# Will this change to a Trainium2 kernel pass its check?

The kernel runs 3 model parts in a row (cnx2, whispe, mpt1b) on the 8 cores of one Trainium2 chip. It is written with Tile and Bass and kept as a source tree under src/, which a build step joins into one file. The check builds it, runs it in the instruction-level simulator with the race detector on, and compares the outputs with a reference. The source before the change passes.

## The change

~~~diff
--- a/src/common/root.py
+++ b/src/common/root.py
@@ -24,8 +24,9 @@
                 cc.remote_dma(places[rank, h], src[starts[h]:starts[h] + 16 * tiles, :], remote_sem=sem, pid=to.peer_pid, routing_id=to.peer_routing_id, dma_engine_mask=few(to.peer_dma_mask, engines))
             if rank == 0:
                 cc.wait_inc(sem, 16 * engines, acquire=[buf[:, :]])
-    def store(self, name, out):
+    def store(self, name, out, after):
         first, tiles, _ = PARTS[name]
+        self.g.nc.sync.keepalive_nop([self.g.nc.sync.lower_ap(after[:])])
         for arm in self.g.tc.SwitchCoreId([mybir.EngineType.SP], n=128):
             if arm.logical % 8 == 0:
                 self.g.nc.sync.dma_start(out=out[first:first + 128 * tiles, :], in_=self.bufs[name][:, :])
--- a/src/mpt1b/plan.py
+++ b/src/mpt1b/plan.py
@@ -10,9 +10,9 @@
     "z3": ("s1", 0, [128, 512], BF),
     "h3a": ("s1", 1024, [128, 4, 64], BF), "h3b": ("s1", 1536, [128, 4, 64], BF),
     "qT3": ("s1", 3072, [128, 128], BF), "prod3": ("s1", 3328, [128, 128], F32), "vT3": ("s1", 3840, [128, 128], F32),
-    "S3": ("s1", 4352, [128, 128], F32), "T3": ("s1", 4864, [128, 129], F32), "P3": ("s1", 5408, [128, 128], BF),
-    "D3": ("s1", 5920, [128, 128], BF), "mix3": ("s1", 6176, [128, 128], BF), "pT3": ("s1", 11584, [128, 2, 64, 2], BF),
-    "o3": ("s1", 6432, [128, 128], BF), "y1r": ("s1", 6944, [128, 1024], BF), "y2": ("s1", 8992, [128, 1024], BF),
+    "S3": ("s1", 4352, [128, 128], F32), "T3": ("wb", 0, [128, 129], F32), "P3": ("wb", 544, [128, 128], BF),
+    "D3": ("wb", 800, [128, 128], BF), "mix3": ("wb", 1056, [128, 128], BF), "pT3": ("s1", 11584, [128, 2, 64, 2], BF),
+    "o3": ("wb", 1312, [128, 128], BF), "y1r": ("wb", 2048, [128, 1024], BF), "y2": ("s1", 8992, [128, 1024], BF),
     "rows3": ("const", 7424, [16, 128], BF), "mxT": ("s1", 11520, [128, 1], F32), "smT": ("s1", 11552, [128, 1], F32),
 }
 ARRIVALS = ("rmix3", "ry2")
--- a/src/schedule.py
+++ b/src/schedule.py
@@ -49,19 +49,18 @@
         fold(g, s)
         columns(g, s, t["rows2"], config2.N_COLS, b[0], t["cols2"])
     st.issue("load.residual", load1.residual(g), queue=g.nc.scalar)
-    st.issue("load.K0", g.K[:4] + load2.qkv_weights(g))
+    st.issue("load.K0", g.K[:4] + load2.qkv_weights(g), after=[t["h12"]])
     consts.selections(g.nc, t, L)
     qkv3.slope_bias(g)
     with L.section("cnx2.up") as s:
         mix3.clear_weights(g, s)
         grn.sizes(g, s, b[7], up(g, s))
     grn.send(g)
-    st.issue("load.wq", g.w3[:1] + g.K[4:7] + g.wo2)
+    st.issue("load.wq", g.w3[:1] + g.K[4:7])
     with L.section("cnx2.gap2") as s:
-        flip(g, s, 0)
-        flip(g, s, 1)
+        for c in range(3):
+            flip(g, s, c)
         columns(g, s, t["rows3"], 16, b[1], t["cols3"])
-        warm(g, s, 4, b[7], t["wdn1"])
     for c in range(3):
         with L.section(f"cnx2.down{c}") as s:
             ready = None
@@ -70,6 +69,7 @@
                 act_table(g, ACT.Exp)
             down1.down(g, s, c, ready)
         down1.send(g, c)
+    st.issue("load.K7", [g.K[7], (t["wo2a"], g.wo2[0][1][:2])], sent=[t["yp12"]])
     with L.section("cnx2.owned") as s:
         down1.down(g, s, 3, only=0)
         m = merge(g, s, False, b[6])
@@ -86,11 +86,10 @@
         g.ex.gather(t["yA"][:, h, :], t["y0"][64 * h:64 * h + 16, :], "R i c -> S (R i) c")
     with L.section("whispe.gap") as s:
         down1.down(g, s, 3, only=1, ring="down1 rest")
-        for c in range(2, 7):
+        for c in range(3, 8):
             flip(g, s, c)
         fold3(g, s, "q")
-    down1.send(g, 3)
-    st.issue("load.o2", g.mlp2, sent=[t["hs2b"]])
+    st.issue("load.o2", [(t["wo2a"], g.wo2[0][1][2:]), g.wo2[1]], sent=[t["hs2b"]])
     a = g.attention = Attention(g)
     with L.section("whispe.first") as s:
         m_q, m_k, m_v = qkv(g, s)
@@ -106,7 +105,7 @@
         a.keep(s, 0)
     a.send_first()
     g.root.collect("y0", t["y0"], 4)
-    st.issue("load.w3", g.w3[1:2] + g.K[7:] + g.V[:7] + g.w3[2:], after=[t["rmixA"]])
+    st.issue("load.w3", g.mlp2 + g.w3[1:2], after=[t["rmixA"]])
 def first_rows(g):
     t, b, st, L, a = g.t, g.banks, g.stream, g.lanes, g.attention
     with L.section("whispe.attend") as s:
@@ -172,17 +171,15 @@
     with L.section("whispe.normB") as s:
         m = oproj(g, s, False, b[4])
         m, _ = pair_norm(g, s, "_B", b[4][:], t["zB"], b[4], config2.EPS, [m], keep=t["x2B"])
-        merge(g, s, True, b[7])
         to_mlp = t["zB"], pair_blocks, (b[5], b[6]), [((t["hsBa"], t["hsBb"]), t["cols2"], config2.COL_GM, config2.COL_BM)], ([m], [m])
         to_channels(g, s, *to_mlp, chunks=(0,))
     with L.section("whispe.normB2") as s:
         to_channels(g, s, *to_mlp, chunks=(1,))
     for c in "ab":
         g.ex.gather(t["hm" + c][:], t["hsB" + c][:], "R p k c -> S p R k c")
-    with L.section("mpt1b.gap") as s:
-        act_table(g, ACT.Exp)
-        flip(g, s, 7, ring="late", dve_too=False)
-    st.issue("load.V", g.V[7:] + load3.out_weights(g), after=[t["hmb"]])
+    down1.send(g, 3)
+    act_table(g, ACT.Exp)
+    st.issue("load.V", g.w3[2:] + g.V + load3.out_weights(g), sent=[t["hsBb"]])
 def next_token(g):
     t, b, L = g.t, g.banks, g.lanes
     with L.section("mpt1b.queries") as s:
@@ -190,7 +187,6 @@
         m, _ = pair_norm(g, s, "_3", t["y1A"][:], t["z3"], t["y1A"], config3.EPS, [m])
         m = qkv3.channels(g, s, b[1:3], [m])
         qkv3.queries(g, s, b[0], m)
-    g.root.collect("y0B", t["y0B"], 4)
     with L.section("mpt1b.scores") as s:
         m_w = fold3(g, s, "v")
         m = scores(g, s, b[1], b[2])
@@ -204,11 +200,11 @@
         with L.section(f"whispe.down{c}") as s:
             mlp.down(g, s, c)
         mlp.send(g, c)
-    for n in ("y0", "y0B"):
-        g.root.store(n, g.outs[0])
     with L.section("mpt1b.mix") as s:
+        merge(g, s, True, b[7])
         mix3.mix(g, s, b[0], b[2], b[6], m)
     mix3.send(g)
+    g.root.collect("y0B", t["y0B"], 4)
 def end(g):
     t, b, L = g.t, g.banks, g.lanes
     with L.section("mpt1b.residual") as s:
@@ -220,6 +216,8 @@
     with L.section("mpt1b.project") as s:
         out3.project(g, s, b[0])
     out3.send(g)
+    for n in ("y0", "y0B"):
+        g.root.store(n, g.outs[0], t["y11"])
     for c in range(2):
         g.root.store_gathered(f"y1{c}", g.outs[1])
     with L.section("mpt1b.finish") as s:
~~~

## Review

The diff moves T3, P3, D3, mix3, o3 and y1r in src/mpt1b/plan.py from pool s1 to pool wb, and it delays weight loads, a merge and sends. Starting from that hunk: which offsets do the moved tiles take in wb, and what do the remaining lines of that plan say about pools and aliases?

~~~text
$ cat -n src/mpt1b/plan.py | sed -n '1,60p'
1	from src.common.consts import BF, F32
2	from src.mpt1b.config import CHUNKS, PER
3	PLAN = {
4	    **{f"K{c}": ("ks", 4096 * c, [128, PER, 2, 128], BF) for c in range(CHUNKS)},
5	    **{f"V{c}": ("ks", 4096 * c, [128, PER, 2, 128], BF) for c in range(CHUNKS)},
6	    **{f"KT{c}": ("kt", 4096 * c, [128, PER, 2, 2, 64], BF) for c in range(CHUNKS)},
7	    "wq3": ("wa", 0, [128, 16, 256], BF), "wk3": ("wa", 8192, [128, 16, 256], BF), "wv3": ("d", 0, [128, 16, 256], BF),
8	    "wo3": ("yr", 0, [128, 16, 2, 128], BF),
9	    "rmix3": ("h1", 8192, [128, 8, 128], BF), "ry2": ("hd", 0, [128, 8, 128], BF),
10	    "z3": ("s1", 0, [128, 512], BF),
11	    "h3a": ("s1", 1024, [128, 4, 64], BF), "h3b": ("s1", 1536, [128, 4, 64], BF),
12	    "qT3": ("s1", 3072, [128, 128], BF), "prod3": ("s1", 3328, [128, 128], F32), "vT3": ("s1", 3840, [128, 128], F32),
13	    "S3": ("s1", 4352, [128, 128], F32), "T3": ("s1", 4864, [128, 129], F32), "P3": ("s1", 5408, [128, 128], BF),
14	    "D3": ("s1", 5920, [128, 128], BF), "mix3": ("s1", 6176, [128, 128], BF), "pT3": ("s1", 11584, [128, 2, 64, 2], BF),
15	    "o3": ("s1", 6432, [128, 128], BF), "y1r": ("s1", 6944, [128, 1024], BF), "y2": ("s1", 8992, [128, 1024], BF),
16	    "rows3": ("const", 7424, [16, 128], BF), "mxT": ("s1", 11520, [128, 1], F32), "smT": ("s1", 11552, [128, 1], F32),
17	}
18	ARRIVALS = ("rmix3", "ry2")
~~~

The hunk's lines show T3 at wb 0, P3 at 544, D3 at 800, mix3 at 1056, o3 at 1312 and y1r at 2048 to 4096 (1024 columns of 2 bytes). Which other tiles lie in wb and in the pools that the K, V and wo3 loads use, and which merge tiles lie where?

~~~text
$ grep -rnE '\(?"(wb|wa|ks|d|yr|h1|hd|kt|s1)", ?[0-9 *a-z+]+|"(wb|ks)"' src
src/mpt1b/plan.py:4:    **{f"K{c}": ("ks", 4096 * c, [128, PER, 2, 128], BF) for c in range(CHUNKS)},
src/mpt1b/plan.py:5:    **{f"V{c}": ("ks", 4096 * c, [128, PER, 2, 128], BF) for c in range(CHUNKS)},
src/mpt1b/plan.py:6:    **{f"KT{c}": ("kt", 4096 * c, [128, PER, 2, 2, 64], BF) for c in range(CHUNKS)},
src/mpt1b/plan.py:7:    "wq3": ("wa", 0, [128, 16, 256], BF), "wk3": ("wa", 8192, [128, 16, 256], BF), "wv3": ("d", 0, [128, 16, 256], BF),
src/mpt1b/plan.py:8:    "wo3": ("yr", 0, [128, 16, 2, 128], BF),
src/mpt1b/plan.py:9:    "rmix3": ("h1", 8192, [128, 8, 128], BF), "ry2": ("hd", 0, [128, 8, 128], BF),
src/mpt1b/plan.py:10:    "z3": ("s1", 0, [128, 512], BF),
src/mpt1b/plan.py:11:    "h3a": ("s1", 1024, [128, 4, 64], BF), "h3b": ("s1", 1536, [128, 4, 64], BF),
src/mpt1b/plan.py:12:    "qT3": ("s1", 3072, [128, 128], BF), "prod3": ("s1", 3328, [128, 128], F32), "vT3": ("s1", 3840, [128, 128], F32),
src/mpt1b/plan.py:13:    "S3": ("s1", 4352, [128, 128], F32), "T3": ("s1", 4864, [128, 129], F32), "P3": ("s1", 5408, [128, 128], BF),
src/mpt1b/plan.py:14:    "D3": ("s1", 5920, [128, 128], BF), "mix3": ("s1", 6176, [128, 128], BF), "pT3": ("s1", 11584, [128, 2, 64, 2], BF),
src/mpt1b/plan.py:15:    "o3": ("s1", 6432, [128, 128], BF), "y1r": ("s1", 6944, [128, 1024], BF), "y2": ("s1", 8992, [128, 1024], BF),
src/mpt1b/plan.py:16:    "rows3": ("const", 7424, [16, 128], BF), "mxT": ("s1", 11520, [128, 1], F32), "smT": ("s1", 11552, [128, 1], F32),
src/cnx2/plan.py:4:    "wup1a": ("wa", 0, [128, 4, 512], BF), "wup1b": ("wa", 4096, [128, 4, 512], BF), "wdn1": ("wa", 8192, [128, 4, 1024], BF),
src/cnx2/plan.py:5:    "xw": ("hd", 0, [124, 1024], BF), "hid1": ("hd", 2048, [128, 4, 768], BF),
src/cnx2/plan.py:6:    "diag": ("d", 0, [128, 56, 128], BF),
src/cnx2/plan.py:7:    **{f"{n}1{c}": (region, 2048 * tiles[0], [128, len(tiles), 1024], BF) for n, region in (("yp", "d"), ("yr", "yr")) for c, tiles in enumerate(CHUNKS)},
src/cnx2/plan.py:8:    **{f"h1{c}": ("h1", 4096 * c, [128, 8, 8, ROWS], BF) for c in range(OWN // ROWS)},
src/cnx2/plan.py:9:    "xT0": ("s1", 0, [128, 4, 102], BF), "xT1": ("s1", 832, [128, 4, 102], BF), "z1": ("s1", 1664, [96, 1024], BF),
src/cnx2/plan.py:10:    "hs1": ("s1", 3712, [128, OWN // ROWS, 8, ROWS], BF),
src/cnx2/plan.py:11:    "xr1": ("s1", 5248, [96, 1024], BF), "ls1": ("s1", 7296, [128, 1024], BF),
src/cnx2/plan.py:12:    "rows1": ("s1", 9344, [72, 128], BF), "move": ("s1", 9600, [128, 102], BF), "move32": ("s1", 11040, [128, 102], F32),
src/cnx2/plan.py:13:    "junk1": ("s1", 9856, [128, 256], BF),
src/cnx2/plan.py:14:    "st1": ("s1", 10624, [96, 2, 6], F32), "mv1": ("s1", 10688, [96, 2], F32), "rs1": ("s1", 10720, [96, 1], F32),
src/cnx2/plan.py:15:    "nm1": ("s1", 10752, [96, 1], F32), "sq1": ("s1", 12096, [128, 12], F32), "size1": ("s1", 10816, [128, 4], F32),
src/cnx2/plan.py:16:    "part1": ("s1", 10848, [128, 1], F32), "allp1": ("s1", 10880, [128, 1], F32), "mine1": ("s1", 9856 + 512, [1, 1], F32), "tot1": ("s1", 10912, [128, 4], F32),
src/cnx2/plan.py:17:    "inv1": ("s1", 10944, [128, 1], F32), "sc1": ("s1", 10976, [128, 4], F32), "gs1": ("s1", 11008, [128, 4], F32),
src/common/arena.py:6:    ("wa", 16384),
src/common/arena.py:7:    ("wb", 38912),
src/common/arena.py:8:    ("ks", 32768),
src/common/arena.py:9:    ("kt", 32768),
src/common/arena.py:10:    ("d", 14336),
src/common/arena.py:11:    ("h1", 12288),
src/common/arena.py:12:    ("hd", 8192),
src/common/arena.py:13:    ("yr", 12288),
src/common/arena.py:14:    ("s1", 12544),
src/common/root.py:5:PLAN = {"land_y10": ("kt", 0, [128, 2, 1024], BF), "land_y11": ("kt", 4096, [128, 2, 1024], BF)}
src/whispe/plan.py:5:    "wqkv2": ("wb", 0, [128, 3, 8, 128], BF), "wo2a": ("wb", 6144, [128, 4, 1024], BF), "wo2b": ("wb", 14336, [128, 4, 1024], BF),
src/whispe/plan.py:6:    "wup2": ("wb", 22528, [128, 8, 512], BF), "wdn2": ("wb", 30720, [128, 4, 1024], BF),
src/whispe/plan.py:7:    **{f"{n}2{c}": ("wb", at + 2048 * tiles[0], [128, len(tiles), 1024], BF) for n, at in (("yp", 6144), ("yr", 14336)) for c, tiles in enumerate(CHUNKS)},
(47 lines in all)
~~~

The plan lines show wb 0 to 4096 shared with wqkv2, and hs1, xr1 and ls1 of the first layer in s1 beside S3 and y2. The merge call of the schedule hunk now runs after scores: where is merge defined, and which lines touch ls1, xr1, the yr1 and yr2 chunks and the moved tiles?

~~~text
$ grep -rnE 'def (merge|fold3|flip|issue|down|send|store|store_gathered|collect|warm|scores|mix|keepalive_nop)\b|"(ls1|xr1|T3|P3|D3|mix3|o3|y1r|S3|wqkv2)"|"(yr|yp)|f"(yr|yp)' src
src/mpt1b/mix.py:5:def mix(g, s, b_p, b_d, b_m, after):
src/mpt1b/mix.py:14:            m = nc.tensor.transpose(ps[hp, 64 * q:64 * q + 64], t["P3"][hp, 64 * q:64 * q + 64], t["ident"][hp, hp])
src/mpt1b/mix.py:16:    s.done(m, t["P3"], t["ident"], b_p)
src/mpt1b/mix.py:24:    m = pe.mark(nc.tensor.matmul(b_d[:, :128], t["ones"][:], t["D3"][:], start=True, stop=True))
src/mpt1b/mix.py:25:    s.done(m, t["ones"], t["D3"], b_d)
src/mpt1b/mix.py:36:    m = dve.mark(nc.vector.tensor_tensor(by_head(t["mix3"][:]), by_head(t["vT3"][:]), b_m[:, :128].rearrange("p (b h) -> p h b", h=2), ALU.add))
src/mpt1b/mix.py:37:    s.done(m, t["mix3"], t["vT3"], b_d, b_m)
src/mpt1b/mix.py:38:def send(g):
src/mpt1b/mix.py:39:    g.ex.gather(g.t["rmix3"][:], g.t["mix3"][:], "R p c -> S p R c")
src/mpt1b/plan.py:8:    "wo3": ("yr", 0, [128, 16, 2, 128], BF),
src/mpt1b/plan.py:13:    "S3": ("s1", 4352, [128, 128], F32), "T3": ("s1", 4864, [128, 129], F32), "P3": ("s1", 5408, [128, 128], BF),
src/mpt1b/plan.py:14:    "D3": ("s1", 5920, [128, 128], BF), "mix3": ("s1", 6176, [128, 128], BF), "pT3": ("s1", 11584, [128, 2, 64, 2], BF),
src/mpt1b/plan.py:15:    "o3": ("s1", 6432, [128, 128], BF), "y1r": ("s1", 6944, [128, 1024], BF), "y2": ("s1", 8992, [128, 1024], BF),
src/mpt1b/cache.py:3:def flip(g, s, c, ring="flip", dve_too=True):
src/mpt1b/scores.py:4:def scores(g, s, b_s, b_t):
src/mpt1b/scores.py:7:    S, T, P, D, mx, sm = (t[n] for n in ("S3", "T3", "P3", "D3", "mxT", "smT"))
src/mpt1b/out.py:8:        s.done(L.act.mark(nc.scalar.copy(t["y1r"][:, 512 * h:512 * h + 512], banks[h][:])), t["y1r"], banks[h])
src/mpt1b/out.py:17:    s.done(L.dve.mark(nc.vector.tensor_copy(t["o3"][:], bank[:, :128])), t["o3"], bank)
src/mpt1b/out.py:18:def send(g):
src/mpt1b/out.py:19:    g.ex.gather(g.t["ry2"][:], g.t["o3"][:], "R p c -> S p R c")
src/mpt1b/out.py:24:        m = L.dve.mark(nc.vector.tensor_tensor(t["y2"][:, cols], t["ry2"][:, 4 * h:4 * h + 4, :].rearrange("p r c -> p (r c)"), t["y1r"][:, cols], ALU.add))
src/mpt1b/out.py:25:    s.done(m, t["y2"], t["ry2"], t["y1r"])
src/mpt1b/out.py:26:def store(g):
src/cnx2/down.py:3:def down(g, s, c, ready=None, only=None, ring="down1"):
src/cnx2/down.py:11:        m = tile_sums(g, s, lambda k: hid[:, k, at:at + 128], t["wdn1"], g.rings[ring], (t[f"yp1{c}"], n))
src/cnx2/down.py:13:def send(g, c):
src/cnx2/down.py:14:    g.ex.scatter(g.t[f"yr1{c}"][:], g.t[f"yp1{c}"][:], "R (S i) t c -> S (R i) t c", sizes={"i": 16})
src/cnx2/norm.py:26:def send(g):
src/cnx2/grn.py:21:def send(g):
src/cnx2/merge.py:3:def merge(g, s, rest, bank):
src/cnx2/merge.py:6:    x = t["xr1"]
src/cnx2/merge.py:10:            terms.append((lambda h, k=tile: t["sel"][:, k, :rows], lambda h, cols, c=c, n=n: t[f"yr1{c}"][:, n, cols]))
src/cnx2/merge.py:11:    used = [x] + [t[n] for n in ("ident", "pick", "brows", "sel")] + [t[f"yr1{c}"] for c in chunks]
src/cnx2/plan.py:7:    **{f"{n}1{c}": (region, 2048 * tiles[0], [128, len(tiles), 1024], BF) for n, region in (("yp", "d"), ("yr", "yr")) for c, tiles in enumerate(CHUNKS)},
src/cnx2/plan.py:11:    "xr1": ("s1", 5248, [96, 1024], BF), "ls1": ("s1", 7296, [128, 1024], BF),
src/cnx2/plan.py:20:ARRIVALS = (*(f"h1{c}" for c in range(OWN // ROWS)), "allp1", "yr10", "yr11", "yr12", "yr13")
src/cnx2/fold.py:4:        nc.vector.tensor_mul(t["wdn1"][:, m, :], t["wdn1"][:, m, :], t["ls1"][:])
src/cnx2/fold.py:5:    m = L.dve.mark(nc.vector.tensor_mul(t["brows"][0:1, :], t["brows"][0:1, :], t["ls1"][0:1, :]))
src/cnx2/fold.py:6:    s.done(m, t["wdn1"], t["brows"], t["ls1"])
src/cnx2/load.py:19:    return [(t["wdn1"], [(t["wdn1"][:, k, :], down[:, k, :]) for k in range(4)]), (t["ls1"], [(t["ls1"][:], ls)])]
(64 lines in all)
~~~

merge is in src/cnx2/merge.py and reads xr1 and the yr1 chunks, and src/mpt1b/scores.py line 7 binds S3, T3, P3 and D3. First hazard: yr1 memory is shared with wo3 in yr, loaded by load.V. Which chunks does merge with rest True read, and where does it write?

~~~text
$ cat -n src/cnx2/merge.py | sed -n '1,40p'
1	from src.cnx2.config import CHUNKS
2	from src.common.partials import add_terms
3	def merge(g, s, rest, bank):
4	    t, L, nc = g.t, g.lanes, g.nc
5	    rows, at, chunks = (32, 64, (3,)) if rest else (64, 0, (0, 1, 2))
6	    x = t["xr1"]
7	    terms = [(lambda h: t["ident"][:96, at:at + rows], lambda h, cols: x[:, cols]), (lambda h: t["pick"][:, 0, :rows], lambda h, cols: t["brows"][:, cols])]
8	    for c in chunks:
9	        for n, tile in enumerate(CHUNKS[c]):
10	            terms.append((lambda h, k=tile: t["sel"][:, k, :rows], lambda h, cols, c=c, n=n: t[f"yr1{c}"][:, n, cols]))
11	    used = [x] + [t[n] for n in ("ident", "pick", "brows", "sel")] + [t[f"yr1{c}"] for c in chunks]
12	    m = add_terms(g, s, bank, [slice(rows * h, rows * h + rows) for h in range(2)], terms, used)
13	    if rest:
14	        L.act.wait(m)
15	        s.done(L.act.mark(nc.scalar.copy(t["y0B"][:], bank[:64, :])), bank, t["y0B"])
16	    return m
~~~

The diff moves T3, P3 and D3, which line 7 of src/mpt1b/scores.py binds, from s1 to wb, where P3 and D3 each get exactly 256 bytes before the next tile (P3 had 512 in s1, D3 already 256). Does any access in scores go past the 256 bytes of P3 or D3, or rely on T3 column 129?

~~~text
$ cat -n src/mpt1b/scores.py | sed -n '1,60p'
1	from src.common import softmax
2	from src.common.consts import ALU
3	from src.mpt1b.config import PAST, PER, SCALE
4	def scores(g, s, b_s, b_t):
5	    t, L, nc = g.t, g.lanes, g.nc
6	    pe, act, dve, pool = L.all
7	    S, T, P, D, mx, sm = (t[n] for n in ("S3", "T3", "P3", "D3", "mxT", "smT"))
8	    caches = [t[f"KT{c}"] for c in range(8)]
9	    for h in range(2):
10	        for b in range(64):
11	            c = h * 64 + b
12	            m = nc.tensor.matmul(b_s[:, c:c + 1], caches[b // PER][:, b % PER, h, :, :].rearrange("p q s -> p (q s)"), t["qT3"][:, c:c + 1], start=True, stop=True)
13	    dve.wait(pe.mark(m))
14	    for h in range(2):
15	        c = slice(h * 64, h * 64 + 64)
16	        m = dve.mark(nc.vector.tensor_scalar(S[:, c], b_s[:, c], SCALE, t["bias3"][:, h:h + 1], ALU.mult, ALU.add))
17	    s.done(m, S, b_s, t["bias3"])
18	    nc.tensor.matmul(b_t[:, PAST:PAST + 1], t["prod3"][:], t["ones32"][:, 0:1], start=True, stop=True)
19	    pe.wait(m)
20	    m = pe.mark(nc.tensor.transpose(b_t[:, :PAST], S[:], t["ident32"][:]))
21	    s.done(m, *caches, t["qT3"], t["prod3"], t["ones32"], t["ident32"], S, b_s, b_t)
22	    m = softmax.largest(g, mx, b_t[:, :PAST + 1], m)
23	    s.done(m, mx, b_t)
24	    m = softmax.exponentials(g, T, b_t[:, :PAST + 1], mx, sm, m)
25	    s.done(m, T, mx, sm, b_t)
26	    softmax.inverse(g, sm, m)
27	    m_w = dve.mark(nc.vector.tensor_scalar_mul(P[:], T[:, :PAST], sm[:, 0:1]))
28	    m_d = dve.mark(nc.vector.tensor_scalar(D[:], t["ident"][:], T[:, PAST:PAST + 1], sm[:, 0:1], ALU.mult, ALU.mult))
29	    s.done(m_w, P)
30	    s.done(m_d, D, T, sm, t["ident"])
31	    return m_w, m_d
~~~

scores.py lines 27 to 28 write full P3 and D3, 256 bytes each, and merge with rest copies its bank into y0B and reads xr1 and yr13. The root hunk adds a keepalive_nop on sync, and the schedule hunks move the y0B collect: where does the root place y0B, and what do collect, store and store_gathered wait on?

~~~text
$ cat -n src/common/root.py | sed -n '1,60p'
1	from concourse import mybir
2	from concourse.replica_groups import get_cc_xor_peer_info
3	from src.common.consts import BF
4	PARTS = {"y0": (0, 4, (0, 64)), "y0B": (512, 2, (0, 32)), "y10": (0, 2, (0, 64)), "y11": (256, 2, (32, 96))}
5	PLAN = {"land_y10": ("kt", 0, [128, 2, 1024], BF), "land_y11": ("kt", 4096, [128, 2, 1024], BF)}
6	ARRIVALS = tuple(PLAN)
7	def few(mask, n):
8	    bits = [1 << b for b in range(16) if mask >> b & 1][:n]
9	    assert len(bits) == n, (mask, n)
10	    return sum(bits)
11	class Root:
12	    def __init__(self, g):
13	        self.g = g
14	        self.bufs = {n: g.nc.dram_tensor(f"root_{n}", [128 * PARTS[n][1], 1024], BF) for n in ("y0", "y0B")}
15	    def arrivals(self):
16	        return [b[:, :] for b in self.bufs.values()]
17	    def collect(self, name, src, engines):
18	        cc, sem, buf, (_, tiles, starts) = self.g.ex.cc, self.g.ex.slot(), self.bufs[name], PARTS[name]
19	        places = buf[:, :].rearrange("(t r i) (h c) -> r h t i c", r=8, i=16, h=2)
20	        for arm in self.g.tc.SwitchCoreId([mybir.EngineType.Pool], n=128):
21	            rank = arm.logical % 8
22	            to = get_cc_xor_peer_info(arm.logical, rank, node_id_4=arm.node_id_4)
23	            for h in range(2):
24	                cc.remote_dma(places[rank, h], src[starts[h]:starts[h] + 16 * tiles, :], remote_sem=sem, pid=to.peer_pid, routing_id=to.peer_routing_id, dma_engine_mask=few(to.peer_dma_mask, engines))
25	            if rank == 0:
26	                cc.wait_inc(sem, 16 * engines, acquire=[buf[:, :]])
27	    def store(self, name, out):
28	        first, tiles, _ = PARTS[name]
29	        for arm in self.g.tc.SwitchCoreId([mybir.EngineType.SP], n=128):
30	            if arm.logical % 8 == 0:
31	                self.g.nc.sync.dma_start(out=out[first:first + 128 * tiles, :], in_=self.bufs[name][:, :])
32	    def gather(self, name, src):
33	        land, (_, tiles, starts) = self.g.t[f"land_{name}"], PARTS[name]
34	        for h in range(2):
35	            self.g.ex.gather(land[:, :, 512 * h:512 * h + 512], src[starts[h]:starts[h] + 16 * tiles, :], "R (t i) c -> S (R i) t c", sizes={"t": tiles})
36	    def store_gathered(self, name, out):
37	        first, tiles, _ = PARTS[name]
38	        self.g.nc.sync.dma_start(out=out[first:first + 128 * tiles, :].rearrange("(t p) c -> p t c", p=128), in_=self.g.t[f"land_{name}"][:])
~~~

root.py shows collect taking a semaphore from ex.slot and, on rank 0, calling wait_inc with the buffer in acquire, and it shows no tile named y11 beyond PARTS. The diff passes y11 as after, yp12 and hsBb as sent, and wo2a as the destination of split loads. Where are those tile names, slot and issue defined, and at which pools?

~~~text
$ grep -rnE 'y11|"y1|f"y|def slot|slots|def issue|"hs|"x2|y0B|"y0|"yA"|def (lower_ap|keepalive_nop|gather|scatter)|^CHUNKS|sent=' src
src/mpt1b/config.py:4:CHUNKS = 8
src/mpt1b/plan.py:15:    "o3": ("s1", 6432, [128, 128], BF), "y1r": ("s1", 6944, [128, 1024], BF), "y2": ("s1", 8992, [128, 1024], BF),
src/mpt1b/out.py:5:        m = L.pe.mark(nc.tensor.matmul(banks[h][:], t["selrow"][:, h, :], t["y1A"][:], start=True, stop=True))
src/mpt1b/out.py:6:        s.done(m, t["selrow"], t["y1A"], banks[h])
src/mpt1b/out.py:8:        s.done(L.act.mark(nc.scalar.copy(t["y1r"][:, 512 * h:512 * h + 512], banks[h][:])), t["y1r"], banks[h])
src/mpt1b/out.py:24:        m = L.dve.mark(nc.vector.tensor_tensor(t["y2"][:, cols], t["ry2"][:, 4 * h:4 * h + 4, :].rearrange("p r c -> p (r c)"), t["y1r"][:, cols], ALU.add))
src/mpt1b/out.py:25:    s.done(m, t["y2"], t["ry2"], t["y1r"])
src/cnx2/down.py:11:        m = tile_sums(g, s, lambda k: hid[:, k, at:at + 128], t["wdn1"], g.rings[ring], (t[f"yp1{c}"], n))
src/cnx2/down.py:14:    g.ex.scatter(g.t[f"yr1{c}"][:], g.t[f"yp1{c}"][:], "R (S i) t c -> S (R i) t c", sizes={"i": 16})
src/cnx2/norm.py:23:    by_place = t["hs1"][:].rearrange("p c k i -> p k c i")
src/cnx2/norm.py:25:    to_channels(g, s, t["z1"], lambda c: row_blocks(c, OWN), g.banks[3:5], sets, after, holds=[t["hs1"]])
src/cnx2/norm.py:28:        g.ex.gather(g.t[f"h1{c}"][:], g.t["hs1"][:, c], "R p k i -> S p R k i")
src/cnx2/config.py:7:CHUNKS = ((0, 1), (2,), (3,), (4, 5))
src/cnx2/merge.py:10:            terms.append((lambda h, k=tile: t["sel"][:, k, :rows], lambda h, cols, c=c, n=n: t[f"yr1{c}"][:, n, cols]))
src/cnx2/merge.py:11:    used = [x] + [t[n] for n in ("ident", "pick", "brows", "sel")] + [t[f"yr1{c}"] for c in chunks]
src/cnx2/merge.py:15:        s.done(L.act.mark(nc.scalar.copy(t["y0B"][:], bank[:64, :])), bank, t["y0B"])
src/cnx2/plan.py:10:    "hs1": ("s1", 3712, [128, OWN // ROWS, 8, ROWS], BF),
src/cnx2/plan.py:18:    "y0": ("s2", 0, [128, 512], BF), "y0B": ("s2", 1024, [64, 512], BF),
src/schedule.py:76:        m, _ = pair_norm(g, s, "_2", b[6][:], t["z2"], b[6], config2.EPS, [m], keep=t["y0"])
src/schedule.py:77:        to_whispe = t["z2"], pair_blocks, (b[7], b[0]), [((t["hs2a"], t["hs2b"]), t["cols2"], config2.COL_GA, config2.COL_BA)], ([m], [m])
src/schedule.py:84:        g.ex.gather(t["h2" + c][:], t["hs2" + c][:], "R p k c -> S p R k c", alone=(c == "b"))
src/schedule.py:86:        g.ex.gather(t["yA"][:, h, :], t["y0"][64 * h:64 * h + 16, :], "R i c -> S (R i) c")
src/schedule.py:93:    st.issue("load.o2", g.mlp2, sent=[t["hs2b"]])
src/schedule.py:108:    g.root.collect("y0", t["y0"], 4)
src/schedule.py:130:        m_z, m_k = pair_norm(g, s, "_A", b[0][:], t["zA"], b[0], config2.EPS, [m_o], keep=t["x2A"], meanwhile=lambda: a.largest(s, 5))
src/schedule.py:174:        m, _ = pair_norm(g, s, "_B", b[4][:], t["zB"], b[4], config2.EPS, [m], keep=t["x2B"])
src/schedule.py:176:        to_mlp = t["zB"], pair_blocks, (b[5], b[6]), [((t["hsBa"], t["hsBb"]), t["cols2"], config2.COL_GM, config2.COL_BM)], ([m], [m])
src/schedule.py:181:        g.ex.gather(t["hm" + c][:], t["hsB" + c][:], "R p k c -> S p R k c")
src/schedule.py:190:        m, _ = pair_norm(g, s, "_3", t["y1A"][:], t["z3"], t["y1A"], config3.EPS, [m])
src/schedule.py:193:    g.root.collect("y0B", t["y0B"], 4)
src/schedule.py:207:    for n in ("y0", "y0B"):
src/schedule.py:219:        g.root.gather(f"y1{c}", t[f"y1{c}"])
src/schedule.py:224:        g.root.store_gathered(f"y1{c}", g.outs[1])
src/common/stream.py:12:    def issue(self, name, loads, after=(), sent=(), queue=None):
src/common/order.py:17:    def __init__(self, *slots):
src/common/order.py:18:        self.slots, self.credits, self.n = slots, [()] * len(slots), 0
src/common/order.py:20:        at = self.n % len(self.slots)
src/common/order.py:23:        return at, self.slots[at]
src/common/root.py:4:PARTS = {"y0": (0, 4, (0, 64)), "y0B": (512, 2, (0, 32)), "y10": (0, 2, (0, 64)), "y11": (256, 2, (32, 96))}
src/common/root.py:5:PLAN = {"land_y10": ("kt", 0, [128, 2, 1024], BF), "land_y11": ("kt", 4096, [128, 2, 1024], BF)}
(61 lines in all)
~~~

Chunk 3 of the first layer is tiles 4 and 5, so yr13 is at 8192 to 12288 in yr while wo3 fills 0 to 8192 there; that overlap is closed. The y11 definition stayed beyond the cut. The diff splits wo2a over two issues and adds sent: how does Stream.issue order and allocate loads?

~~~text
$ cat -n src/common/stream.py | sed -n '1,50p'
1	def by_columns(out, src):
2	    return [(out[:, k:k + 4, c:c + 256], src[:, k:k + 4, c:c + 256]) for k in range(0, out.shape[1], 4) for c in range(0, out.shape[2], 256)]
3	class Stream:
4	    DEPTH = 40
5	    def __init__(self, tc):
6	        self.tc, self.nc = tc, tc.nc
7	        self.ring = [tc.alloc_semaphore(f"load{i}") for i in range(self.DEPTH)]
8	        self.gate, self.next = tc.alloc_semaphore("gate"), 0
9	    def _slot(self):
10	        self.next += 1
11	        return self.ring[(self.next - 1) % self.DEPTH]
12	    def issue(self, name, loads, after=(), sent=(), queue=None):
13	        queue, table = queue or self.nc.sync, {}
14	        assert len(loads) <= self.DEPTH
15	        with self.tc.tile_critical(name=name, done=table):
16	            if after or sent:
17	                if after:
18	                    queue.keepalive_nop([queue.lower_ap(t[:]) for t in after])
19	                if sent:
20	                    queue.clobber_nop([queue.lower_ap(t[:]) for t in sent])
21	                queue.nop().then_inc(self.gate, 1)
22	                table[(self.gate, 1)] = [t[:] for t in (*after, *sent)]
23	            for tensor, parts in loads:
24	                slot = self._slot()
25	                for out, src in parts:
26	                    queue.dma_start(out=out, in_=src).then_inc(slot, 16)
27	                table[(slot, 16 * len(parts))] = [tensor[:]]
~~~

stream.py shows a 40-deep semaphore ring and one critical section per issue, with clobber_nop given the tensors in sent; how a wrapped slot is kept apart is not shown there. The diff reorders scatter, gathers and collect: where are ex.slot, gather and scatter defined, and what sets the number of slots?

~~~text
$ grep -rnE 'slot\(|class Exchange|alloc_semaphore|alone|def gather|def scatter|wait_inc|"(wb|s2)", ?[0-9]+|f"y1|"y1[AB01]|"sel"|keep=' src
src/mpt1b/fold.py:2:def fold(g, s, n, alone=False, tiles=range(8)):
src/mpt1b/fold.py:6:        if alone:
src/mpt1b/fold.py:13:    if not alone:
src/mpt1b/out.py:5:        m = L.pe.mark(nc.tensor.matmul(banks[h][:], t["selrow"][:, h, :], t["y1A"][:], start=True, stop=True))
src/mpt1b/out.py:6:        s.done(m, t["selrow"], t["y1A"], banks[h])
src/cnx2/merge.py:10:            terms.append((lambda h, k=tile: t["sel"][:, k, :rows], lambda h, cols, c=c, n=n: t[f"yr1{c}"][:, n, cols]))
src/cnx2/merge.py:11:    used = [x] + [t[n] for n in ("ident", "pick", "brows", "sel")] + [t[f"yr1{c}"] for c in chunks]
src/cnx2/plan.py:18:    "y0": ("s2", 0, [128, 512], BF), "y0B": ("s2", 1024, [64, 512], BF),
src/schedule.py:76:        m, _ = pair_norm(g, s, "_2", b[6][:], t["z2"], b[6], config2.EPS, [m], keep=t["y0"])
src/schedule.py:84:        g.ex.gather(t["h2" + c][:], t["hs2" + c][:], "R p k c -> S p R k c", alone=(c == "b"))
src/schedule.py:130:        m_z, m_k = pair_norm(g, s, "_A", b[0][:], t["zA"], b[0], config2.EPS, [m_o], keep=t["x2A"], meanwhile=lambda: a.largest(s, 5))
src/schedule.py:174:        m, _ = pair_norm(g, s, "_B", b[4][:], t["zB"], b[4], config2.EPS, [m], keep=t["x2B"])
src/schedule.py:190:        m, _ = pair_norm(g, s, "_3", t["y1A"][:], t["z3"], t["y1A"], config3.EPS, [m])
src/schedule.py:219:        g.root.gather(f"y1{c}", t[f"y1{c}"])
src/schedule.py:224:        g.root.store_gathered(f"y1{c}", g.outs[1])
src/common/norm.py:14:def pair_norm(g, s, key, src, z, src_tensor, eps, after=(), keep=None, meanwhile=None):
src/common/arena.py:7:    ("wb", 38912),
src/common/arena.py:15:    ("s2", 23808),
src/common/stream.py:7:        self.ring = [tc.alloc_semaphore(f"load{i}") for i in range(self.DEPTH)]
src/common/stream.py:8:        self.gate, self.next = tc.alloc_semaphore("gate"), 0
src/common/stream.py:9:    def _slot(self):
src/common/stream.py:24:                slot = self._slot()
src/common/order.py:4:        self.engine, self.sem, self.n, self.base = engine, tc.alloc_semaphore(name), 0, 0
src/common/root.py:4:PARTS = {"y0": (0, 4, (0, 64)), "y0B": (512, 2, (0, 32)), "y10": (0, 2, (0, 64)), "y11": (256, 2, (32, 96))}
src/common/root.py:18:        cc, sem, buf, (_, tiles, starts) = self.g.ex.cc, self.g.ex.slot(), self.bufs[name], PARTS[name]
src/common/root.py:26:                cc.wait_inc(sem, 16 * engines, acquire=[buf[:, :]])
src/common/root.py:32:    def gather(self, name, src):
src/common/consts.py:12:    "sel": ("const", 2560, [128, 6, 64], BF), "eps": ("const", 3328, [128, 2], F32),     "selrow": ("const", 3392, [128, 2, 128], BF), "ones32": ("const", 3904, [128, 1], F32), "halves": ("const", 7200, [128, 2, 16], BF), "mod16": ("const", 7296, [128, 16], F32),
src/common/consts.py:29:    v, ident, sel, selrow = nc.vector, t["ident"], t["sel"], t["selrow"]
src/common/consts.py:47:    lanes.settle(*(t[n] for n in ("mean4096", "pick", "halves", "sel", "ones32", "ident32", "selrow")))
src/common/exchange.py:2:class Exchange:
src/common/exchange.py:5:    def slot(self):
src/common/exchange.py:8:    def _send(self, dst, src, alone=False, **how):
src/common/exchange.py:9:        sem = self.slot()
src/common/exchange.py:11:        self.cc.wait_inc(sem, inc, acquire=[dst], block_collective=alone)
src/common/exchange.py:12:    def gather(self, dst, src, pattern, sizes=None, alone=False):
src/common/exchange.py:13:        self._send(dst, src, alone, repeat=pattern, sizes=sizes)
src/common/exchange.py:14:    def scatter(self, dst, src, pattern, sizes=None, alone=False):
src/common/exchange.py:15:        self._send(dst, src, alone, rearrange=pattern, sizes=sizes)
src/whispe/mlp.py:32:            terms.append((lambda h, k=tile: t["sel"][:, k, rows], lambda h, cols, a=arrived[-1], n=n: a[:, n, cols]))
(61 lines in all)
~~~

exchange.py lines 5 to 11 give each send one slot and a wait_inc; the slot count was not shown. The wb grep was cut before the end, with whispe/plan.py lines 5 to 7 in wb. Which further tiles of that plan lie in wb or s2, next to y0B, which is now written later, and near y1r?

~~~text
$ cat -n src/whispe/plan.py | sed -n '1,40p'
1	from src.common.consts import BF, F32
2	from src.common.norm import stats_plan
3	from src.whispe.config import CHUNKS
4	PLAN = {
5	    "wqkv2": ("wb", 0, [128, 3, 8, 128], BF), "wo2a": ("wb", 6144, [128, 4, 1024], BF), "wo2b": ("wb", 14336, [128, 4, 1024], BF),
6	    "wup2": ("wb", 22528, [128, 8, 512], BF), "wdn2": ("wb", 30720, [128, 4, 1024], BF),
7	    **{f"{n}2{c}": ("wb", at + 2048 * tiles[0], [128, len(tiles), 1024], BF) for n, at in (("yp", 6144), ("yr", 14336)) for c, tiles in enumerate(CHUNKS)},
8	    "h2a": ("h1", 0, [128, 8, 4, 64], BF), "h2b": ("h1", 4096, [128, 8, 4, 64], BF),
9	    "hma": ("h1", 0, [128, 8, 4, 64], BF), "hmb": ("h1", 4096, [128, 8, 4, 64], BF),
10	    "yA": ("h1", 8192, [128, 2, 512], BF), "rmixA": ("h1", 10240, [128, 8, 64], BF), "rmix": ("h1", 11264, [128, 8, 64], BF),
11	    "rypAa": ("hd", 4096, [128, 256], BF), "rypAb": ("hd", 4608, [128, 256], BF), "rsA": ("hd", 5120, [128, 512], BF),
12	    "hid2": ("d", 8192, [128, 4, 512], BF),
13	    "rows2": ("s1", 12288, [48, 128], BF),
14	    "z2": ("s2", 2048, [128, 512], BF), "zA": ("s2", 3072, [128, 512], BF), "zB": ("s2", 2048, [128, 512], BF),
15	    "hs2a": ("s2", 4096, [128, 4, 64], BF), "hs2b": ("s2", 4608, [128, 4, 64], BF),
16	    "qT": ("s2", 5120, [128, 512], BF), "kT": ("s2", 6144, [128, 512], BF), "v2": ("s2", 7168, [128, 4, 128], BF),
17	    **{f"Pw{i}": ("s2", at, [128, 512], BF) for i, at in enumerate((8192, 9216, 19072, 20096))},
18	    "PT0": ("s2", 10240, [128, 4, 128], BF), "PT1": ("s2", 11264, [128, 4, 128], BF),
19	    "mixA": ("s2", 12288, [128, 64], BF), "mixT": ("s2", 12416, [128, 8, 4, 16], BF), "x2A": ("s2", 13440, [128, 512], F32),
20	    "hAa": ("s2", 15488, [128, 4, 64], BF), "hAb": ("s2", 16000, [128, 4, 64], BF), "hidA": ("s2", 16512, [128, 4, 64], BF),
21	    "ypAa": ("s2", 17024, [128, 256], BF), "ypAb": ("s2", 17536, [128, 256], BF), "sA": ("s2", 3072, [16, 512], BF), "y1A": ("s2", 18048, [128, 512], BF),
22	    "x2B": ("s2", 19072, [128, 512], F32), "hsBa": ("s2", 21120, [128, 4, 64], BF), "hsBb": ("s2", 21632, [128, 4, 64], BF),
23	    "y10": ("s2", 22144, [128, 512], BF), "y11": ("s2", 2048, [128, 512], BF),
24	    **{n: (*where, F32) for n, where in stats_plan(("_2", "_A", "_3", "_B"), "s2", 23168).items()},
25	    **{f"{n}{2 * r + i}": (region, at + 64 * j + 32 * i, [128, 1], F32) for r, (region, at) in enumerate((("s2", 23680), ("s1", 12160))) for j, n in enumerate(("mx", "sm")) for i in range(2)},
26	}
27	ARRIVALS = ("h2a", "h2b", "hma", "hmb", "yA", "rmixA", "rmix", "rypAa", "rypAb", "rsA", "yr20", "yr21", "yr22")
~~~

whispe/plan.py puts no tile over wb 0 to 4096 but its own wqkv2, and hid2 lies in d 8192 to 12288 exactly over yp13, now sent later. The diff also takes act_table out of its section. How do act_table, the bank rings, slot and the wo2 and w3 lists look?

~~~text
$ grep -rnE 'act_table|act_func|self\.rings|rings =|Ring\(|"late"|fold3\(|[^_]merge\(|\.sems|sems\[|wo2 =|\.w3 =|mlp2 =|"wo2a"|"wq3"|"hid2"|"down1 rest"|def section|down1\.send|ring=' src
src/mpt1b/plan.py:7:    "wq3": ("wa", 0, [128, 16, 256], BF), "wk3": ("wa", 8192, [128, 16, 256], BF), "wv3": ("d", 0, [128, 16, 256], BF),
src/mpt1b/cache.py:3:def flip(g, s, c, ring="flip", dve_too=True):
src/mpt1b/qkv.py:40:    s.last(L.pe, *(t[n] for n in ("wq3", "wk3", "h3a", "h3b")), bank)
src/cnx2/down.py:3:def down(g, s, c, ready=None, only=None, ring="down1"):
src/cnx2/merge.py:3:def merge(g, s, rest, bank):
src/schedule.py:11:from src.common.warm import act_table, warm
src/schedule.py:22:    g.rings = {"flip": Ring(*b[3:7]), "late": Ring(b[3], b[7]), "down1": Ring(*b[0:6]), "down1 rest": Ring(b[1], b[2]), "down2": Ring(*(b[i] for i in (2, 4, 5, 7, 0, 3, 6)))}
src/schedule.py:39:    g.wo2, g.mlp2, g.w3 = load2.out_weights(g), load2.mlp(g), load3.weights(g)
src/schedule.py:44:        act_table(g, ACT.Gelu_apprx_tanh)
src/schedule.py:70:                act_table(g, ACT.Exp)
src/schedule.py:72:        down1.send(g, c)
src/schedule.py:75:        m = merge(g, s, False, b[6])
src/schedule.py:88:        down1.down(g, s, 3, only=1, ring="down1 rest")
src/schedule.py:91:        fold3(g, s, "q")
src/schedule.py:92:    down1.send(g, 3)
src/schedule.py:142:        act_table(g, ACT.Gelu_apprx_tanh)
src/schedule.py:169:        fold3(g, s, "k")
src/schedule.py:175:        merge(g, s, True, b[7])
src/schedule.py:183:        act_table(g, ACT.Exp)
src/schedule.py:184:        flip(g, s, 7, ring="late", dve_too=False)
src/schedule.py:195:        m_w = fold3(g, s, "v")
src/schedule.py:198:        act_table(g, ACT.Gelu_apprx_tanh)
src/common/warm.py:8:def act_table(g, func):
src/common/warm.py:9:    g.nc.scalar.preload_act_table(func)
src/common/order.py:48:    def section(self, name):
src/common/exchange.py:7:        return self.cc.sems[self.next - 1]
src/whispe/mlp.py:11:    out, src = t["hid2"][:, m, :].rearrange("p (m r i) -> p r m i", r=8, i=16), bank[:].rearrange("p (r m i) -> p r m i", r=8, i=16)
src/whispe/mlp.py:13:    s.done(m_a, t["hid2"], t["cols2"], bank)
src/whispe/mlp.py:19:        m = tile_sums(g, s, lambda k: t["hid2"][:, k, tile * 128:(tile + 1) * 128], t["wdn2"], g.rings["down2"], (t[f"yp2{c}"], n))
src/whispe/mlp.py:20:    s.done(m, t["hid2"], t["wdn2"])
src/whispe/plan.py:5:    "wqkv2": ("wb", 0, [128, 3, 8, 128], BF), "wo2a": ("wb", 6144, [128, 4, 1024], BF), "wo2b": ("wb", 14336, [128, 4, 1024], BF),
src/whispe/plan.py:12:    "hid2": ("d", 8192, [128, 4, 512], BF),
src/whispe/attend.py:9:        self.score = Ring(b[3], b[4], b[2])
src/whispe/attend.py:10:        self.weight = Ring(*((t[f"Pw{i}"], t[f"mx{i}"], t[f"sm{i}"]) for i in range(AHEAD)))
src/whispe/attend.py:11:        self.turned = Ring((b[5], t["PT0"]), (b[6], t["PT1"]))
src/whispe/attend.py:12:        self.out = Ring(b[7], b[1])
src/whispe/load.py:18:    return [(t[n], by_columns(t[n], src[:, at:at + 4, :])) for n, at in (("wo2a", 0), ("wo2b", 4))]
src/whispe/oproj.py:13:    return add_terms(g, s, bank, (slice(0, 64), slice(64, 128)), terms, [mix, res] + [t[n] for n in ("wo2a", "wo2b", "ident", "pick", "brows")])
~~~

slot indexes cc.sems by a rising next without a wrap on line 7, act_table preloads a table, and by_columns gives wo2a four parts. Line 219 gathers y1 before the store hunk. Do the lines around the moved merge, collect and stores write y11 first, and which banks and tiles do they use?

~~~text
$ cat -n src/schedule.py | sed -n '160,229p'
160	        a.keep(s, 5)
161	        a.value(s, 7)
162	        a.keep(s, 6)
163	        a.keep(s, 7)
164	    a.send()
165	def own_rows(g):
166	    t, b, st, L = g.t, g.banks, g.stream, g.lanes
167	    with L.section("whispe.owned") as s:
168	        warm(g, s, 6, b[4], t["wdn2"])
169	        fold3(g, s, "k")
170	        mlp_first.owned(g, s, b[0])
171	    mlp_first.send_owned(g)
172	    with L.section("whispe.normB") as s:
173	        m = oproj(g, s, False, b[4])
174	        m, _ = pair_norm(g, s, "_B", b[4][:], t["zB"], b[4], config2.EPS, [m], keep=t["x2B"])
175	        merge(g, s, True, b[7])
176	        to_mlp = t["zB"], pair_blocks, (b[5], b[6]), [((t["hsBa"], t["hsBb"]), t["cols2"], config2.COL_GM, config2.COL_BM)], ([m], [m])
177	        to_channels(g, s, *to_mlp, chunks=(0,))
178	    with L.section("whispe.normB2") as s:
179	        to_channels(g, s, *to_mlp, chunks=(1,))
180	    for c in "ab":
181	        g.ex.gather(t["hm" + c][:], t["hsB" + c][:], "R p k c -> S p R k c")
182	    with L.section("mpt1b.gap") as s:
183	        act_table(g, ACT.Exp)
184	        flip(g, s, 7, ring="late", dve_too=False)
185	    st.issue("load.V", g.V[7:] + load3.out_weights(g), after=[t["hmb"]])
186	def next_token(g):
187	    t, b, L = g.t, g.banks, g.lanes
188	    with L.section("mpt1b.queries") as s:
189	        m = mlp_first.total(g, s)
190	        m, _ = pair_norm(g, s, "_3", t["y1A"][:], t["z3"], t["y1A"], config3.EPS, [m])
191	        m = qkv3.channels(g, s, b[1:3], [m])
192	        qkv3.queries(g, s, b[0], m)
193	    g.root.collect("y0B", t["y0B"], 4)
194	    with L.section("mpt1b.scores") as s:
195	        m_w = fold3(g, s, "v")
196	        m = scores(g, s, b[1], b[2])
197	        m = *m, qkv3.values(g, s, b[3], m_w)
198	        act_table(g, ACT.Gelu_apprx_tanh)
199	        for n, bank in enumerate((b[4], b[5], b[7], b[1])):
200	            if n == 3:
201	                L.pe.wait(*m)
202	            mlp.up(g, s, n, bank)
203	    for c in range(3):
204	        with L.section(f"whispe.down{c}") as s:
205	            mlp.down(g, s, c)
206	        mlp.send(g, c)
207	    for n in ("y0", "y0B"):
208	        g.root.store(n, g.outs[0])
209	    with L.section("mpt1b.mix") as s:
210	        mix3.mix(g, s, b[0], b[2], b[6], m)
211	    mix3.send(g)
212	def end(g):
213	    t, b, L = g.t, g.banks, g.lanes
214	    with L.section("mpt1b.residual") as s:
215	        out3.residual(g, s, (b[1], b[3]))
216	    for c in range(2):
217	        with L.section(f"whispe.total{c}") as s:
218	            mlp.total(g, s, c, b[6])
219	        g.root.gather(f"y1{c}", t[f"y1{c}"])
220	    with L.section("mpt1b.project") as s:
221	        out3.project(g, s, b[0])
222	    out3.send(g)
223	    for c in range(2):
224	        g.root.store_gathered(f"y1{c}", g.outs[1])
225	    with L.section("mpt1b.finish") as s:
226	        out3.finish(g, s)
227	    out3.store(g)
~~~

schedule.py line 219 gathers y1 from its two tiles before lines 222 and 223, where the stores now go, so the y11 wait names written data. The merge bank 7 is used in mpt1b.scores, an earlier section. Open: the order of the yp13 send and hid2, and whether load slots wrap. Does the changed kernel pass?

## Verdict

1. The change delays weight loads, the chunk 3 scatter, its merge, the y0B collect and the root stores, and moves T3, P3, D3, mix3, o3 and y1r to wb.
2. Weightiest risk: the late merge reads xr1, s1 5248 to 7296 (cnx2/plan.py 11, merge.py 6), after scores has written T3, P3 and D3 (scores.py 24 to 28). At the old offsets these overlap xr1. In wb they end at 516, 800 and 1056; mix3 ends at 1312, o3 at 1568, y1r at 4096. S3 ends at 4864, y2 starts at 8992. xr1 stays intact.
3. The new wb bytes lie in wqkv2 (0 to 6144); wo2a and yp2 start at 6144. That wqkv2 is no longer read is likely.
4. yr13 is at yr 8192 to 12288; wo3 ends at 8192, so its load spares the merge input.
5. hid2 covers yp13 in d, 8192 to 12288. The scatter now precedes mpt1b.scores, where mlp.up writes hid2; that Tile makes the write wait for the send is likely, not read.
6. ex.slot indexes with a rising counter (exchange.py 7), so reordered sends likely keep separate semaphores. Reuse of the 40 load slots remains open.
7. Flip 7 precedes the V loads in program order. The wo2a halves are two of four column parts each. y11 is gathered at line 219, before the stores. No wait cycle appears in the lines read.
8. The balance favours a pass.

Forecast: passes.

## The check

~~~text
tile_stack_cnx2_whispe_mpt1b.py: 40 modules, 1376 lines
Relative error of output 0 in the simulator: 2.859e-03
Relative error of output 1 in the simulator: 4.538e-03
Relative error of output 2 in the simulator: 5.964e-03
1 passed
~~~

## What the pass rests on

The check passed, so the move of T3, P3 and D3 off the xr1 bytes looks like the choice that carries the change. arena.py lines 6 to 15 showed only region sizes. How does the arena turn a plan entry into a tensor, and does overlap make one tensor wait for the release of another?

~~~text
$ cat -n src/common/arena.py | sed -n '1,60p'
1	from concourse import mybir
2	SIZE = 212480
3	REGIONS, _at = {}, 0
4	for _name, _bytes in (
5	    ("const", 8192),
6	    ("wa", 16384),
7	    ("wb", 38912),
8	    ("ks", 32768),
9	    ("kt", 32768),
10	    ("d", 14336),
11	    ("h1", 12288),
12	    ("hd", 8192),
13	    ("yr", 12288),
14	    ("s1", 12544),
15	    ("s2", 23808),
16	):
17	    REGIONS[_name] = (_at, _bytes)
18	    _at += _bytes
19	assert _at <= SIZE, _at
20	class Arena:
21	    def __init__(self, nc, stack):
22	        self.nc = nc
23	        stack.enter_context(nc.sbuf_tensor("arena", [128, SIZE], mybir.dt.uint8))
24	        self.base = nc.sbuf_base - SIZE
25	        self.banks = [stack.enter_context(nc.psum_tensor(f"bank{i}", [128, 512], mybir.dt.float32)) for i in range(8)]
26	    def place(self, name, region, at, shape, dtype):
27	        size = mybir.dt.size(dtype)
28	        for n in shape[1:]:
29	            size *= n
30	        start, room = REGIONS[region]
31	        assert at % 32 == 0 and at + size <= room, (name, at, size, room)
32	        return self.nc.alloc_sbuf_tensor_at(name, shape, dtype, offset=self.base + start + at)
33	    def place_all(self, plan):
34	        return {n: self.place(n, *where) for n, where in plan.items()}
~~~

arena.py line 32 places each plan entry at a fixed offset with no release, so overlapping entries are separate tensors over the same bytes. If P3 goes back to s1 5408, a write lands inside xr1 before merge reads it. Where in the libraries is such a read checked, at build or in the simulator?

~~~text
$ grep -rnE 'potentially conflicting|uninitialized|last_writ|conflicting with' lib/concourse
(library or docs, not printed)
~~~

merge passes its terms and tiles to add_terms in src/common/partials.py, whose imports stand on line 2 of merge.py. The P3 write lies in scores and the xr1 read in the mix section. Does add_terms read all xr1 columns as a matmul operand?

~~~text
$ cat -n src/common/partials.py | sed -n '1,40p'
1	def tile_sums(g, s, lhs, w, ring, out):
2	    L, nc = g.lanes, g.nc
3	    for h, (lane, copy) in enumerate(((L.dve, nc.vector.tensor_copy), (L.act, nc.scalar.copy))):
4	        cols = slice(512 * h, 512 * h + 512)
5	        at, bank = ring.take(L.pe)
6	        for m in range(4):
7	            mm = nc.tensor.matmul(bank[:], lhs(m), w[:, m, cols], start=(m == 0), stop=(m == 3))
8	        mm = L.pe.mark(mm)
9	        lane.wait(mm)
10	        m = lane.mark(copy(out[0][:, out[1], cols], bank[:]))
11	        ring.give(at, m)
12	        s.done(mm, bank)
13	        s.done(m, bank, out[0])
14	    return mm
15	def add_terms(g, s, bank, places, terms, tensors):
16	    L, nc = g.lanes, g.nc
17	    for n, (lhs, rhs) in enumerate(terms):
18	        for h, rows in enumerate(places):
19	            m = nc.tensor.matmul(bank[rows, :], lhs(h), rhs(h, slice(512 * h, 512 * h + 512)), start=(n == 0), stop=(n == len(terms) - 1))
20	    m = L.pe.mark(m)
21	    s.done(m, bank, *tensors)
22	    return m
~~~

add_terms multiplies both 512-column halves of xr1 straight from SBUF (partials.py 17 to 19), so any overwritten byte is read; the grep over lib/concourse pointed to check_uninitialized_reads in timeline_sim.py 176 and bass_interp_rust.pyi 453, not to the message. Does P3 alone, put back at s1 5408, make the check report that read?

The move of P3 to wb keeps P3's write off the xr1 bytes that the delayed merge reads. xr1 fills s1 5248 to 7296; P3, 128 columns of 2 bytes, fills 5408 to 5664 at its old offset. The arena places both at fixed offsets with no release. Without the move, line 27 of scores.py overwrites those xr1 bytes before merge reads them in mpt1b.mix. In the changed schedule, program order itself puts the write first. The check should report a read of xr1 whose bytes were last written through P3.

~~~diff
--- a/src/mpt1b/plan.py
+++ b/src/mpt1b/plan.py
@@ -10,7 +10,7 @@
     "z3": ("s1", 0, [128, 512], BF),
     "h3a": ("s1", 1024, [128, 4, 64], BF), "h3b": ("s1", 1536, [128, 4, 64], BF),
     "qT3": ("s1", 3072, [128, 128], BF), "prod3": ("s1", 3328, [128, 128], F32), "vT3": ("s1", 3840, [128, 128], F32),
-    "S3": ("s1", 4352, [128, 128], F32), "T3": ("wb", 0, [128, 129], F32), "P3": ("wb", 544, [128, 128], BF),
+    "S3": ("s1", 4352, [128, 128], F32), "T3": ("wb", 0, [128, 129], F32), "P3": ("s1", 5408, [128, 128], BF),
     "D3": ("wb", 800, [128, 128], BF), "mix3": ("wb", 1056, [128, 128], BF), "pT3": ("s1", 11584, [128, 2, 64, 2], BF),
     "o3": ("wb", 1312, [128, 128], BF), "y1r": ("wb", 2048, [128, 1024], BF), "y2": ("s1", 8992, [128, 1024], BF),
     "rows3": ("const", 7424, [16, 128], BF), "mxT": ("s1", 11520, [128, 1], F32), "smT": ("s1", 11552, [128, 1], F32),
~~~

The build should succeed and the simulator should stop with a bad read: a PE matmul of merge, partials.py line 19, likely reads xr1 bytes potentially conflicting with P3. No deadlock and no race should be named.

~~~text
tile_stack_cnx2_whispe_mpt1b.py: 40 modules, 1376 lines
E   concourse.bass_interp.WorkerFailure: Worker process crashed during simulation: 1 (exit code 1), 2 (exit code 1), 3 (exit code 1), 4 (exit code 1), 5 (exit code 1), 6 (exit code 1), 7 (exit code 1), 8 (exit code 1)
E   Worker 1 raised RuntimeError: Attempt to read data for sbuf tensor timed_kernel/xr1_134 (id: 47) accessed memory that's potentially conflicting with
E     - timed_kernel/P3_265 (debug: Some(OpDebugInfo(OpDebugInfoData { op_name: None, tensorizer_id: None, filename: Some("tile_stack_cnx2_whispe_mpt1b.py"), lineno: Some(35), bass_funcname: Some("common_arena__Arena.place"), kernel_name: Some("test_tile_stack_cnx2_whispe_mpt1b:timed_kernel"), 
E    [len(self.mem_ids) = 189]
E   caused by RuntimeError: in instruction I-2712: OpDebugInfo(OpDebugInfoData { op_name: None, tensorizer_id: None, filename: Some("tile_stack_cnx2_whispe_mpt1b.py"), lineno: Some(328), bass_funcname: Some("common_partials__add_terms"), kernel_name: Some("test_tile_stack_cnx2_whispe_mpt1b:timed_kernel"), 
E   (The other workers' errors are in this exception's `raised`, and on stderr.)
1 failed
~~~

## Why

The change runs merge with rest True in mpt1b.mix, after scores, and merge still reads xr1, at s1 5248 to 7296 (src/cnx2/merge.py, src/cnx2/plan.py). P3, which scores.py line 27 writes, formerly lay at s1 5408 to 5664, inside that range; the change puts it in wb at 544. With P3 alone put back, the check failed: worker 1 reported, in add_terms, a read of xr1 potentially conflicting with P3. The runs do not isolate the moves of T3, D3, mix3, o3 and y1r, or the order of the yp13 send and the hid2 write. Here merge's read of xr1 held where it stood before P3's write in program order or where P3 lay in other bytes, and failed where P3's write came first over xr1's bytes.

Read before the verdict: src/mpt1b/plan.py:1-60, src/cnx2/merge.py:1-40, src/mpt1b/scores.py:1-60, src/common/root.py:1-60, src/common/stream.py:1-50, src/whispe/plan.py:1-40, src/schedule.py:160-229.
